# Will this change to a Trainium2 kernel pass its check?

The kernel runs 3 model parts in a row (unet, mamba780, pythia1b) on the 8 cores of one Trainium2 chip. It is written with Tile and Bass and kept as a source tree under src/, which a build step joins into one file. The check builds it, runs it in the instruction-level simulator with the race detector on, and compares the outputs with a reference. The source before the change passes.

## The change

~~~diff
--- a/src/loads.py
+++ b/src/loads.py
@@ -42,7 +42,9 @@
 def project(k):
     return 7, by_chunk(k.s.wmo, k.i["mamba780_w_o"][:, :], 3) + by_chunk(k.s.pup, k.i["pythia1b_w_up"][:, :], 8)
 def tail(k):
-    return 2, by_chunk(k.s.pk, k.i["pythia1b_w_k"][:, :], 2) + by_chunk(k.s.pv, k.i["pythia1b_w_v"][:, :], 2)
+    return 2, by_chunk(k.s.pk, k.i["pythia1b_w_k"][:, :], 2)
+def tail_out(k):
+    return 4, by_chunk(k.s.pv, k.i["pythia1b_w_v"][:, :], 2)
 def norm(k):
     return 6, cache(k.s.val, k.i["pythia1b_v_past"]) + by_chunk(k.s.po, k.i["pythia1b_w_o"][:, :], 2) + by_chunk(k.s.pdown, k.i["pythia1b_w_down"][:, :], 8)
 
--- a/src/mamba/intake.py
+++ b/src/mamba/intake.py
@@ -16,7 +16,6 @@
     mine = bass.ds(k.pid * OUT, OUT)
     nc.sync.dma_start(out=s.xres24[:], in_=k.y0d[CUT:T, mine])
     nc.sync.dma_start(out=s.xres[:], in_=k.y0d[0:T, mine].rearrange("(a p) c -> p a c", p=128))
-    nc.sync.dma_start(out=k.o[0][:, :], in_=k.y0d[:, 0:1280])
 def repeat(k):
     for n in range(2):
         for a in range(5):
--- a/src/mamba/output.py
+++ b/src/mamba/output.py
@@ -1,13 +1,14 @@
-from src.common import exchange
+from src.common import exchange, stream
 from src.common.types import OP, X
 from src.mamba.config import EPS, OUT, TAIL
 INNER = 3072
-def tail(k):
+def tail(k, loads):
     nc, s = k.nc, k.s
     with exchange.opened(k, [s.mg24all[:], s.ss24all[:]], 2) as cc:
         exchange.gather(k, cc, [(s.mg24all[:], s.mg24[:].rearrange("p n t -> p (n t)"), "R p f -> S p R f", None), (s.ss24all[:], s.ss24[:], "R p f -> S (R p) f", None)])
     done = {(k.pe, 2): [s.mg24all[:], s.ss24all[:], s.onesf[:], s.wmo[:]], (k.dve, 2): [s.y1t[:], s.r24[:], s.xres24[:], *k.whole(6, 7)], (k.pool, 1): [s.r24[:], s.mhalf[:]]}
     with k.tc.tile_critical(name="mamba_tail_out", done=done):
+        stream.issue(k, done, loads, [(k.pe, 1)])
         for c in range(24):
             m = nc.tensor.matmul(k.bank(6, TAIL, OUT), lhsT=s.mg24all[:, c // 3, TAIL * (c % 3) : TAIL * (c % 3) + TAIL], rhs=s.wmo[:, c, :], start=c == 0, stop=c == 23)
         m.then_inc(k.pe, 1)
--- a/src/pythia/heads.py
+++ b/src/pythia/heads.py
@@ -7,33 +7,34 @@
     def columns(n):
         w, e = (s.pq, s.pk, s.pv)[n // 2], n % 2
         for c in range(CHUNKS):
-            m = t.matmul(k.bank(6, 128, B, B * n), lhsT=w[:, c, 128 * e : 128 * e + 128], rhs=s.ha[:, c, :], start=c == 0, stop=c == CHUNKS - 1)
+            m = t.matmul(k.bank(6 if n < 4 else 4, 128, B, B * (n % 4)), lhsT=w[:, c, 128 * e : 128 * e + 128], rhs=s.ha[:, c, :], start=c == 0, stop=c == CHUNKS - 1)
         return m
     def hidden(tiles):
         for n in tiles:
             for c in range(CHUNKS):
                 m = t.matmul(k.bank(7, 128, B, B * n), lhsT=s.pup[:, c, 128 * n : 128 * n + 128], rhs=s.hm[:, c, :], start=c == 0, stop=c == CHUNKS - 1)
-        m.then_inc(k.pe, 1)
+        return m
     for n in range(4):
+        m = columns(n)
+    m.then_inc(k.pe, 1)
+    for n in (4, 5):
         m = columns(n)
     m.then_inc(k.pe, 1)
     t.wait_ge(k.dve, 1)
     t.matmul(k.bank(5, 128, 2 * B).rearrange("p (n b) -> p n b", b=B), lhsT=s.pswap[:], rhs=s.qkv[:, 0:4:2, :], start=True, stop=True).then_inc(k.pe, 1)
-    for n in (4, 5):
-        m = columns(n)
-    m.then_inc(k.pe, 1)
-    hidden(range(0, 4))
+    hidden(range(0, 4)).then_inc(k.pe, 1)
     t.wait_ge(k.dve, 4)
     for b in range(B):
         for e in range(2):
             m = t.matmul(k.bank(5, 128, 1, b), lhsT=s.kt[:, e, b, :], rhs=s.qb[:, e, b : b + 1], start=e == 0, stop=e == 1)
     m.then_inc(k.pe, 1)
+    hidden(range(4, 6))
     t.wait_ge(k.dve, 6)
     for e in range(2):
         t.matmul(k.bank(6, B, 1, S), lhsT=s.prod[:, e, :], rhs=s.onesf[:, 0:1], start=e == 0, stop=e == 1)
     t.wait_ge(k.dve, 7)
     t.matmul(k.bank(6, B, S), lhsT=s.st[:], rhs=s.identf[:], start=True, stop=True).then_inc(k.pe, 1)
-    hidden(range(4, 8))
+    hidden(range(6, 8)).then_inc(k.pe, 1)
     t.wait_ge(k.dve, 10)
     t.matmul(k.bank(5, 128, B), lhsT=s.pp[:, 0:S], rhs=s.ident[0:B, 0:B], start=True, stop=True)
     t.wait_ge(k.dve, 11)
@@ -53,15 +54,15 @@
         v.tensor_tensor(dst, src, s.vp[:, b0 : b0 + n].unsqueeze(2).broadcast_to([128, n, B]), OP.add).then_inc(k.dve, 1)
     v.wait_ge(k.pe, 1)
     biased(s.qkv[:, 0:4, :], 6, 0, 4, bq)
-    v.wait_ge(k.pe, 2)
+    v.wait_ge(k.pe, 3)
     v.tensor_scalar(s.rtmp[:], k.bank(5, 128, 2 * B).rearrange("p (n b) -> p n b", b=B), sin, None, OP.mult).then_inc(k.dve, 1)
     v.wait_ge(k.dve, 2)
     v.scalar_tensor_tensor(turned, turned, cos, s.rtmp[:], OP.mult, OP.add).then_inc(k.dve, 1)
     v.wait_ge(k.dve, 3)
     v.tensor_scalar(s.qb[:], s.qkv[:, 0:2, :], SCALE, None, OP.mult).then_inc(k.dve, 1)
     v.scalar_tensor_tensor(s.prod[:], s.qkv[:, 0:2, :], SCALE, s.qkv[:, 2:4, :], OP.mult, OP.mult).then_inc(k.dve, 1)
-    v.wait_ge(k.pe, 3)
-    biased(s.qkv[:, 4:6, :], 6, 4, 2, bq + 4)
+    v.wait_ge(k.pe, 2)
+    biased(s.qkv[:, 4:6, :], 4, 0, 2, bq + 4)
     v.wait_ge(k.pe, 5)
     v.tensor_copy(s.st[:], k.bank(5, 128, B)).then_inc(k.dve, 1)
     v.wait_ge(k.pe, 6)
@@ -84,7 +85,7 @@
     inner = [s.qkv[:], s.qb[:], s.prod[:], s.st[:], s.pp[:], s.dg[:], s.ptk[:], s.ident[:]]
     done = {(k.pe, 3): [s.pq[:], s.pk[:], s.pv[:], s.ha[:]], (k.pe, 7): [s.pup[:], s.hm[:]],
             (k.pe, 9): [s.pswap[:], s.identf[:], s.ones[:], s.onesf[:], s.kt[:], s.val[:], *inner, *k.whole(5)],
-            (k.dve, 15): [*inner, s.vp[:], s.rtmp[:], s.sm[:], s.pex[:], s.mixf[:], s.up[:], s.mixk[:], *k.whole(5, 6, 7)],
+            (k.dve, 15): [*inner, s.vp[:], s.rtmp[:], s.sm[:], s.pex[:], s.mixf[:], s.up[:], s.mixk[:], *k.whole(4, 5, 6, 7)],
             (k.act, 2): [s.hid[:], s.up[:], s.pex[:], s.sm[:], s.spare[:], s.mhalf[:]]}
     with k.tc.tile_critical(name="pythia_heads", done=done):
         tensor_engine(k)
--- a/src/pythia/intake.py
+++ b/src/pythia/intake.py
@@ -2,6 +2,7 @@
 from src.common import exchange, stream
 from src.common.types import OP
 from src.common.vectors import COLS
+from src.common.warm import busy
 from src.pythia.config import B, EPS
 def receive(k):
     s = k.s
@@ -12,7 +13,7 @@
     nc, s = k.nc, k.s
     v = nc.vector
     used = [s.yg[:], s.lst[:], s.lmv[:], s.pn[:], s.hwa[:], s.hwm[:], s.vp[:]]
-    done = {(k.pe, 1): [s.pn[:], s.ident[:]], (k.dve, 10): [s.ha[:]], (k.dve, 14): [s.hm[:], *used, *k.whole(5)], (k.pool, 1): [s.lmv[:], s.mhalf[:]]}
+    done = {(k.pe, 1): [s.pn[:], s.ident[:], s.ones[:], *k.whole(6)], (k.dve, 10): [s.ha[:]], (k.dve, 14): [s.hm[:], *used, *k.whole(5)], (k.pool, 1): [s.lmv[:], s.mhalf[:]]}
     with k.tc.tile_critical(name="pythia_norm", done=done):
         stream.issue(k, done, loads, [(k.dve, 1)])
         for c in range(3):
@@ -27,6 +28,7 @@
         nc.gpsimd.tensor_tensor(s.lmv[:, 3:4], s.lmv[:, 2:3], s.mhalf[0:B], OP.pow).then_inc(k.pool, 1)
         v.wait_ge(k.pool, 1)
         v.tensor_scalar(s.pn[:], s.yg[:, 0:1536], s.lmv[:, 0:1], s.lmv[:, 3:4], OP.subtract, OP.mult).then_inc(k.dve, 1)
+        busy(k, 16, 6)
         nc.tensor.wait_ge(k.dve, 7)
         for c in range(12):
             m = nc.tensor.matmul(k.bank(5, 128, B, B * c), lhsT=s.pn[:, 128 * c : 128 * c + 128], rhs=s.ident[0:B, 0:B], start=True, stop=True)
--- a/src/schedule.py
+++ b/src/schedule.py
@@ -35,7 +35,7 @@
     m_in.local_moves(k)
     m_tail.tail(k, loads.tail(k))
     gates.gate(k, 0)
-    m_out.tail(k)
+    m_out.tail(k, loads.tail_out(k))
     p_in.receive(k)
     cache.turn_keys(k, 6, 12, (6, 7))
     gates.gate(k, 1)
@@ -43,6 +43,7 @@
     gates.grams(k)
 def pythia(k):
     p_in.norm(k, loads.norm(k))
+    k.nc.sync.dma_start(out=k.o[0][:, :], in_=k.y0d[:, 0:1280])
     ssd.mix(k)
     heads.heads(k)
     p_in.residual(k)
~~~

## Review

The diff rewrites the matmul order, the semaphore counts and a bank index in src/pythia/heads.py, so that file is the first to open from its hunks. Which bank does each matmul of the tensor engine write there, and which count does each vector wait name before the change?

~~~text
$ cat -n src/pythia/heads.py | sed -n '1,80p'
1	from src.common.tables import ahead
2	from src.common.types import FN, OP, X
3	from src.common.vectors import COLS
4	from src.pythia.config import B, CHUNKS, S, SCALE, UP
5	def tensor_engine(k):
6	    s, t = k.s, k.nc.tensor
7	    def columns(n):
8	        w, e = (s.pq, s.pk, s.pv)[n // 2], n % 2
9	        for c in range(CHUNKS):
10	            m = t.matmul(k.bank(6, 128, B, B * n), lhsT=w[:, c, 128 * e : 128 * e + 128], rhs=s.ha[:, c, :], start=c == 0, stop=c == CHUNKS - 1)
11	        return m
12	    def hidden(tiles):
13	        for n in tiles:
14	            for c in range(CHUNKS):
15	                m = t.matmul(k.bank(7, 128, B, B * n), lhsT=s.pup[:, c, 128 * n : 128 * n + 128], rhs=s.hm[:, c, :], start=c == 0, stop=c == CHUNKS - 1)
16	        m.then_inc(k.pe, 1)
17	    for n in range(4):
18	        m = columns(n)
19	    m.then_inc(k.pe, 1)
20	    t.wait_ge(k.dve, 1)
21	    t.matmul(k.bank(5, 128, 2 * B).rearrange("p (n b) -> p n b", b=B), lhsT=s.pswap[:], rhs=s.qkv[:, 0:4:2, :], start=True, stop=True).then_inc(k.pe, 1)
22	    for n in (4, 5):
23	        m = columns(n)
24	    m.then_inc(k.pe, 1)
25	    hidden(range(0, 4))
26	    t.wait_ge(k.dve, 4)
27	    for b in range(B):
28	        for e in range(2):
29	            m = t.matmul(k.bank(5, 128, 1, b), lhsT=s.kt[:, e, b, :], rhs=s.qb[:, e, b : b + 1], start=e == 0, stop=e == 1)
30	    m.then_inc(k.pe, 1)
31	    t.wait_ge(k.dve, 6)
32	    for e in range(2):
33	        t.matmul(k.bank(6, B, 1, S), lhsT=s.prod[:, e, :], rhs=s.onesf[:, 0:1], start=e == 0, stop=e == 1)
34	    t.wait_ge(k.dve, 7)
35	    t.matmul(k.bank(6, B, S), lhsT=s.st[:], rhs=s.identf[:], start=True, stop=True).then_inc(k.pe, 1)
36	    hidden(range(4, 8))
37	    t.wait_ge(k.dve, 10)
38	    t.matmul(k.bank(5, 128, B), lhsT=s.pp[:, 0:S], rhs=s.ident[0:B, 0:B], start=True, stop=True)
39	    t.wait_ge(k.dve, 11)
40	    t.matmul(k.bank(5, 128, B, 32), lhsT=s.ones[0:B, :], rhs=s.dg[:], start=True, stop=True).then_inc(k.pe, 1)
41	    t.wait_ge(k.dve, 12)
42	    for b in range(B):
43	        for e in range(2):
44	            m = t.matmul(k.bank(6, 128, 1, B * e + b), lhsT=s.val[:, b, 128 * e : 128 * e + 128], rhs=s.ptk[:, b : b + 1], start=True, stop=True)
45	    m.then_inc(k.pe, 1)
46	def vector_engine(k):
47	    s, v = k.s, k.nc.vector
48	    bq, bu = COLS["b_q"][0], COLS["b_up"][0]
49	    cos, sin = (s.vp[:, COLS[n][0] : COLS[n][0] + 1] for n in ("cos", "sin"))
50	    turned = s.qkv[:, 0:4:2, :]
51	    def biased(dst, bank, n0, n, b0):
52	        src = k.bank(bank, 128, B * n, B * n0).rearrange("p (n b) -> p n b", b=B)
53	        v.tensor_tensor(dst, src, s.vp[:, b0 : b0 + n].unsqueeze(2).broadcast_to([128, n, B]), OP.add).then_inc(k.dve, 1)
54	    v.wait_ge(k.pe, 1)
55	    biased(s.qkv[:, 0:4, :], 6, 0, 4, bq)
56	    v.wait_ge(k.pe, 2)
57	    v.tensor_scalar(s.rtmp[:], k.bank(5, 128, 2 * B).rearrange("p (n b) -> p n b", b=B), sin, None, OP.mult).then_inc(k.dve, 1)
58	    v.wait_ge(k.dve, 2)
59	    v.scalar_tensor_tensor(turned, turned, cos, s.rtmp[:], OP.mult, OP.add).then_inc(k.dve, 1)
60	    v.wait_ge(k.dve, 3)
61	    v.tensor_scalar(s.qb[:], s.qkv[:, 0:2, :], SCALE, None, OP.mult).then_inc(k.dve, 1)
62	    v.scalar_tensor_tensor(s.prod[:], s.qkv[:, 0:2, :], SCALE, s.qkv[:, 2:4, :], OP.mult, OP.mult).then_inc(k.dve, 1)
63	    v.wait_ge(k.pe, 3)
64	    biased(s.qkv[:, 4:6, :], 6, 4, 2, bq + 4)
65	    v.wait_ge(k.pe, 5)
66	    v.tensor_copy(s.st[:], k.bank(5, 128, B)).then_inc(k.dve, 1)
67	    v.wait_ge(k.pe, 6)
68	    v.reduce_max(s.sm[:, 0:1], k.bank(6, B, S + 1), axis=X, negate=True).then_inc(k.dve, 1)
69	    v.wait_ge(k.act, 1)
70	    v.reciprocal(s.sm[:, 2:3], s.sm[:, 1:2]).then_inc(k.dve, 1)
71	    v.wait_ge(k.dve, 9)
72	    v.tensor_scalar(s.pp[:, 0 : S + 1], s.pex[:], s.sm[:, 2:3], None, OP.mult).then_inc(k.dve, 1)
73	    v.wait_ge(k.dve, 10)
74	    v.tensor_scalar(s.dg[:], s.ident[0:B, 0:B], s.pp[:, S : S + 1], None, OP.mult).then_inc(k.dve, 1)
75	    v.wait_ge(k.pe, 8)
76	    v.tensor_copy(s.ptk[:], k.bank(5, 128, B)).then_inc(k.dve, 1)
77	    v.tensor_tensor(s.mixf[:], s.qkv[:, 4:6, :], k.bank(5, 128, B, 32).unsqueeze(1).broadcast_to([128, 2, B]), OP.mult).then_inc(k.dve, 1)
78	    biased(s.up[:], 7, 0, UP, bu)
79	    v.wait_ge(k.pe, 9)
80	    v.wait_ge(k.dve, 13)
~~~

Lines 9 to 11 put all six column groups into bank 6 and lines 54 to 66 name the old counts; in the changed order the swap carries pe 3 and the v columns pe 2. Bank 4 (heads), bank 6 (busy), the pv load, y0d and the norm block are open. From the diff's names whole, busy, stream.issue and y0d: which lines of src define and use them?

~~~text
$ grep -rnE 'def (whole|bank|busy|issue|by_chunk|cache)\b|busy\(|whole\(|y0d|stream\.issue\(' src
src/main.py:25:    k.y0d = nc.dram_tensor("y0_rows", [512, 1536], BF)
src/mamba/gates.py:5:    done = {(k.pe, 1): [s.wz[:], s.xg[:]], (k.dve, 1): [s.rbc[:], *k.whole(2)], (k.act, 1): [s.gate[:], s.wtmp[:]]}
src/mamba/gates.py:16:    with k.tc.tile_critical(name="mamba_grams", done={(k.pe, 1): [s.bcall[:]], (k.act, 1): [s.gt[:], *k.whole(0)]}):
src/mamba/intake.py:15:    nc.sync.dma_start(out=k.y0d[:, 1280:1536], in_=k.y0d[:, 0:256])
src/mamba/intake.py:17:    nc.sync.dma_start(out=s.xres24[:], in_=k.y0d[CUT:T, mine])
src/mamba/intake.py:18:    nc.sync.dma_start(out=s.xres[:], in_=k.y0d[0:T, mine].rearrange("(a p) c -> p a c", p=128))
src/mamba/intake.py:19:    nc.sync.dma_start(out=k.o[0][:, :], in_=k.y0d[:, 0:1280])
src/mamba/output.py:9:    done = {(k.pe, 2): [s.mg24all[:], s.ss24all[:], s.onesf[:], s.wmo[:]], (k.dve, 2): [s.y1t[:], s.r24[:], s.xres24[:], *k.whole(6, 7)], (k.pool, 1): [s.r24[:], s.mhalf[:]]}
src/mamba/output.py:27:        done = {(k.pe, 3): [*(m[:] for m in x), s.wmo[:]], (k.pool, 1): [s.r2[:], s.mhalf[:]], (k.dve, 5): [s.ssall[:], s.r2[:], s.xres[:], *k.whole(0, 2, 4)]}
src/mamba/tail.py:10:    done = {(k.pe, 8): [*every, s.bcall[:], s.nsel[:], s.negmask[:], s.dtv[:], s.identf[:], *k.whole(0, 2, 4, 5, 6)], (k.act, 1): [s.ex24[:], *k.whole(4)],
src/mamba/tail.py:11:            (k.dve, 11): [s.mg24[:]], (k.dve, 13): [*every, s.sel[:], s.w24[:], s.gate24[:], s.skipv[:], s.vm[:], s.ss24[:], *k.whole(0, 2, 5, 6)]}
src/mamba/tail.py:13:        stream.issue(k, done, loads)
src/mamba/project.py:92:        done = {(k.pe, 24): [*x, s.sel5[:], s.wu[:], s.wz[:], s.wdb[:], s.dtap[:], s.btap[:], s.ones[:], s.identf[:], s.u[:], s.ub[:], s.sq[:], s.rt[:], s.xg[:], *k.whole(*range(8))],
src/mamba/project.py:93:                (k.act, 15): [s.bcl[:]], (k.act, 20): [*x, s.spare[:], s.act3[:], s.gate24[:], s.dtv[:], s.sq[:], s.rbc[:], s.dtc[:], s.mhalf[:], *k.whole(0, 2, 7)],
src/mamba/project.py:94:                (k.dve, 26): [*x, s.xg[:], s.gamf[:], s.u[:], s.ub[:], s.rem[:], s.run[:], s.parts[:], s.hi[:], s.rt[:], s.rbc[:], s.gate24[:], s.ones96[:], s.dtc[:], *k.whole(0, 4, 5, 6, 7)],
src/mamba/project.py:97:            stream.issue(k, done, loads, [(k.dve, 10)])
src/mamba/ssd.py:69:        done = {(k.pe, 15): [*inner, s.sel[:], s.nsel[:], s.parts[:], s.ident[:], s.negmask[:], s.vdt[:], s.ones[:]], (k.act, 9): [*inner, *k.whole(0, 2)],
src/mamba/ssd.py:70:                (k.dve, 16): [*inner, s.gt[:], s.act3[:], s.skipv[:], s.gate[:], s.vm[:], s.ssrow[:], *k.whole(4, 5, 6)]}
src/pythia/intake.py:15:    done = {(k.pe, 1): [s.pn[:], s.ident[:]], (k.dve, 10): [s.ha[:]], (k.dve, 14): [s.hm[:], *used, *k.whole(5)], (k.pool, 1): [s.lmv[:], s.mhalf[:]]}
src/pythia/intake.py:17:        stream.issue(k, done, loads, [(k.dve, 1)])
src/pythia/output.py:8:        done = {(k.pe, 1): [s.pdown[:], s.hid[:], s.po[:], s.mixk[:]], (k.dve, 1): [s.part[:], *k.whole(7)]}
src/pythia/output.py:25:        done = {(k.pe, 1): [s.fsum[:], s.identf[:]], (k.dve, 2): [s.parts8[:], s.fsum[:], s.res[:], s.xb[:], *k.whole(5)]}
src/pythia/cache.py:4:    done = {(k.pe, n): [s.kn[:], s.ident[:]], (k.act, n - n // 2): [s.kt[:], *k.whole(banks[0])], (k.dve, n // 2): [s.kt[:], *k.whole(banks[1])]}
src/pythia/heads.py:86:            (k.pe, 9): [s.pswap[:], s.identf[:], s.ones[:], s.onesf[:], s.kt[:], s.val[:], *inner, *k.whole(5)],
src/pythia/heads.py:87:            (k.dve, 15): [*inner, s.vp[:], s.rtmp[:], s.sm[:], s.pex[:], s.mixf[:], s.up[:], s.mixk[:], *k.whole(5, 6, 7)],
src/common/warm.py:2:    busy(k, n, bank).then_inc(k.pe, 1)
src/common/warm.py:3:def busy(k, n, bank):
src/common/kit.py:15:    def bank(self, b, rows=128, cols=512, at=0):
src/common/kit.py:18:    def whole(self, *numbers):
src/common/stream.py:3:def issue(k, done, loads, gate=()):
src/unet/proj.py:13:        done = {(k.pe, 2): [s.wos[:], s.wo0[:], s.wo1[:], s.mixs_all[:], s.mix0_all[:], s.mix1_all[:]], (k.pe, 5): [s.qsel[:], s.pb[:], s.ident[:], s.ones[:], *k.whole(6)],
src/unet/proj.py:14:                (k.dve, 1): [s.y0a[:]], (k.dve, 2): [s.y0b[:], s.x1a[:], s.x1b[:], s.uvec[:], *k.whole(0, 2)], (k.act, 3): [s.y0tok[:], s.pb[:], *k.whole(2, 4, 5)]}
src/unet/proj.py:18:                    busy(k, 12, 6)
src/unet/proj.py:51:    rows = k.y0d[:, 0:1280].rearrange("(a p) c -> p a c", p=128)
src/unet/intake.py:21:        used = [*constants(s), *k.whole(0, 2, 7)]
src/unet/intake.py:22:        done = {(k.pe, 5): [s.xt[:], s.vrow_u[:]], (k.pe, 6): [s.ident[:], s.ones[:], *k.whole(5)], (k.act, 3): [s.x0a[:], s.x0b[:], s.x0q[:]], (k.act, 4): [s.hla[:]], (k.act, 5): [s.hlb[:], s.spare[:], *used], (k.dve, 12): [*used, *k.whole(6)], (k.pool, 1): used}
src/unet/conv.py:44:        used = [*constants(s), *k.whole(0, 2, 7)]
src/unet/conv.py:46:                (k.pe, 10): [s.ident[:], s.ones[:], *k.whole(6)], (k.pool, 1): used}
src/unet/conv.py:52:            stream.issue(k, done, loads, [(k.pe, 3)])
src/unet/conv.py:56:            busy(k, 8, 6)
(50 lines in all)
~~~

The grep printed most of its 50 matches and placed issue at src/common/stream.py:3, busy at src/common/warm.py:3 and bank and whole at src/common/kit.py:15-18. The changed block in mamba/output.py calls stream.issue with gate (k.pe, 1). Which engine and queue does issue use, and does it claim the loaded tile or count into done?

~~~text
$ cat -n src/common/stream.py | sed -n '1,40p'
1	SLOTS = 16
2	DEPTH = 3
3	def issue(k, done, loads, gate=()):
4	    first, units = loads
5	    for sem, value in gate:
6	        k.nc.sync.wait_ge(sem, value)
7	    for n, (tensor, dst, src) in enumerate(units):
8	        if n >= DEPTH:
9	            k.nc.sync.wait_ge(k.ring[(first + n - DEPTH) % SLOTS], 16)
10	        k.nc.sync.dma_start(out=dst, in_=src).then_inc(k.ring[(first + n) % SLOTS], 16)
11	        done[(k.ring[(first + n) % SLOTS], 16)] = [tensor[:]]
12	def together(k, done, slot, tensor, parts, queue):
13	    for dst, src in parts:
14	        queue.dma_start(out=dst, in_=src).then_inc(k.small[slot], 16)
15	    done[(k.small[slot], 16 * len(parts))] = [tensor[:]]
16	def vectors(k, name, loads, more=(0, [])):
17	    done = {}
18	    with k.tc.tile_critical(name=name, done=done):
19	        issue(k, done, more)
20	        for slot, tensor, parts in loads:
21	            together(k, done, slot, tensor, parts, k.nc.sync)
22	def start(k, x, first, weights):
23	    done = {}
24	    with k.tc.tile_critical(name="first_loads", done=done):
25	        issue(k, done, x)
26	        for slot, tensor, parts in first:
27	            together(k, done, slot, tensor, parts, k.nc.scalar)
28	        issue(k, done, weights, [(k.small[slot], 16 * len(parts))])
~~~

The same grep left the operands of busy unseen; the diff now calls busy(k, 16, 6) in src/pythia/intake.py and adds ones and bank 6 to done under (k.pe, 1). Which tiles does busy read, which bank does it write, and does it wait or increment anything?

~~~text
$ cat -n src/common/warm.py | sed -n '1,20p'
1	def warm(k, n, bank):
2	    busy(k, n, bank).then_inc(k.pe, 1)
3	def busy(k, n, bank):
4	    for _ in range(n):
5	        m = k.nc.tensor.matmul(k.bank(bank), lhsT=k.s.ident[:], rhs=k.s.ones[:, 0:1].broadcast_to([128, 512]), start=True, stop=True)
6	    return m
~~~

The grep named src/common/kit.py:15-18 as the home of bank and whole, on which the new bank 4 entry in heads.py depends. Is a bank a fixed tile, and where are the semaphores pe, dve, act and pool allocated?

~~~text
$ cat -n src/common/kit.py | sed -n '1,60p'
1	import concourse.bass as bass
2	import numpy as np
3	class Kit:
4	    def __init__(self, tc, ins, outs, s, banks):
5	        self.tc, self.nc, self.i, self.o, self.s, self.banks = tc, tc.nc, ins, outs, s, banks
6	        self.pe, self.act, self.dve, self.pool = (tc.alloc_semaphore(n) for n in ("pe", "act", "dve", "pool"))
7	        self.ring = [tc.alloc_semaphore(f"load{n}") for n in range(16)]
8	        self.small = [tc.alloc_semaphore(f"small{n}") for n in range(8)]
9	        table = np.array([[1.0 - r % 2, r % 2] for r in range(8)], np.float32)
10	        self.halves = tc.nc.inline_tensor(table, name="half_of_pair")
11	    def read_index(self):
12	        nc = self.nc
13	        self.pid = nc.s_assert_within(nc.sync.partition_id(), 0, 7)
14	        self.pair = nc.s_assert_within((self.pid >> 1) * 64 + 1024, 1024, 1216)
15	    def bank(self, b, rows=128, cols=512, at=0):
16	        tensor, first = self.banks[b]
17	        return tensor[0:rows, first + at : first + at + cols]
18	    def whole(self, *numbers):
19	        return list({id(self.banks[b][0]): self.banks[b][0][:] for b in numbers}.values())
20	    def own(self, ap, n):
21	        cut = bass.ds(self.pid * n, n)
22	        return ap[cut] if ap.ndim == 1 else ap[:, cut]
23	    def low(self):
24	        return bass.ds(self.nc.s_assert_within(self.pid * 32 + 3072, 3072, 3296), 32)
25	    def own_row(self):
26	        return bass.ds(self.pid, 1)
27	    def shared(self, ap):
28	        cut = bass.ds(self.pair, 64)
29	        return ap[cut] if ap.ndim == 1 else ap[:, cut]
~~~

Lines 3 to 11 of stream.py keep loads on sync with ring slots, busy reads ident and ones, and whole merges banks that share a tensor; clearing between blocks was not shown. The pv load now starts inside mamba_tail_out. Where is pv placed, and where are the banks allocated?

~~~text
$ grep -rnE '\bpv\b|"(pv|pk|wmo|mg24all|ss24all|ones|ident)"|banks\b.*=|alloc|addr|offset|\bat\(|PSUM|psum' src
src/mamba/plan.py:4:    ("wmo", "w_mamba", 9216, (128, 24, 192), BF),
src/mamba/plan.py:45:    ("mg24all", "act", 30240, (128, 8, 72), BF),
src/mamba/plan.py:46:    ("ss24all", "act", 31392, (8, 24), F32),
src/pythia/plan.py:5:    ("pk", "w_pythia", 8192, (128, 16, 256), BF),
src/pythia/plan.py:6:    ("pv", "w_pythia", 16384, (128, 16, 256), BF),
src/pythia/cache.py:11:                m = nc.tensor.matmul(k.bank(banks[i % 2], 128, 128, 128 * q), lhsT=s.kn[:, 2 * g + q // 2, 128 * (q % 2) : 128 * (q % 2) + 128], rhs=s.ident[:], start=True, stop=True)
src/pythia/cache.py:13:            src = k.bank(banks[i % 2]).rearrange("p (q e s) -> p e q s", q=2, e=2)
src/pythia/heads.py:8:        w, e = (s.pq, s.pk, s.pv)[n // 2], n % 2
src/pythia/heads.py:85:    done = {(k.pe, 3): [s.pq[:], s.pk[:], s.pv[:], s.ha[:]], (k.pe, 7): [s.pup[:], s.hm[:]],
src/common/kit.py:5:        self.tc, self.nc, self.i, self.o, self.s, self.banks = tc, tc.nc, ins, outs, s, banks
src/common/kit.py:6:        self.pe, self.act, self.dve, self.pool = (tc.alloc_semaphore(n) for n in ("pe", "act", "dve", "pool"))
src/common/kit.py:7:        self.ring = [tc.alloc_semaphore(f"load{n}") for n in range(16)]
src/common/kit.py:8:        self.small = [tc.alloc_semaphore(f"small{n}") for n in range(8)]
src/common/arena.py:19:    nc.alloc_sbuf_tensor("slab_head", [P, 8], F32)
src/common/arena.py:21:    nc.alloc_sbuf_tensor("slab", [P, (TOTAL + 128) // 4], F32)
src/common/arena.py:23:    for name, zone, offset, shape, dtype in (row for plan in plans for row in plan):
src/common/arena.py:25:        assert offset % 32 == 0 and offset + width(shape, dtype) <= size, (name, offset, width(shape, dtype), size)
src/common/arena.py:26:        setattr(s, name, nc.alloc_sbuf_tensor_at(name, list(shape), dtype, offset=base + start + offset))
src/common/arena.py:31:        pair = nc.alloc_psum_tensor(f"bank{b}", [P, 1024], F32)
src/common/arena.py:33:    return out + [(nc.alloc_psum_tensor(f"bank{b}", [P, 512], F32), 0) for b in range(4, 8)]
src/common/consts.py:3:    ("ident", "const", 0, (128, 128), BF),
src/common/consts.py:5:    ("ones", "const", 768, (128, 128), BF),
src/build.py:89:            self.edits.append((n.lineno, n.col_offset, n.end_col_offset, new))
src/build.py:95:                self.edit(n.lineno, n.col_offset, n.id, new)
src/build.py:103:                        self.edits.append((a.lineno, a.col_offset, a.end_col_offset, f"{a.name} as {self.prefix}{short}"))
src/build.py:105:                        self.edits.append((a.lineno, a.col_offset, a.end_col_offset, f"{a.name}, {short} as {self.prefix}{short}"))
src/build.py:108:            self.edits.append((n.lineno, n.col_offset, n.end_col_offset, "global " + ", ".join(self.prefix + x for x in n.names)))
src/build.py:112:            self.edit(n.lineno, line.index(n.name.encode(), line.index(b"class " if isinstance(n, ast.ClassDef) else b"def ", n.col_offset) + 4), n.name, self.prefix + n.name)
src/loads.py:45:    return 2, by_chunk(k.s.pk, k.i["pythia1b_w_k"][:, :], 2) + by_chunk(k.s.pv, k.i["pythia1b_w_v"][:, :], 2)
~~~

The diff edits schedule.py around lines 35 to 46, moving the o[0] copy behind the norm and the pv load into the output tail. Which blocks stand, in order, between those points, and which of them come after the norm with bank 4 or bank 6 in their done lists printed above?

~~~text
$ cat -n src/schedule.py | sed -n '1,60p'
1	from src import loads
2	from src.common import consts, stream, vectors
3	from src.mamba import gates, intake as m_in, output as m_out, project as m_pr, ssd, steps, tail as m_tail
4	from src.pythia import cache, heads, intake as p_in, output as p_out
5	from src.unet import attention as u_at, conv, intake as u_in, proj, qkv as u_qkv
6	def run(k):
7	    with k.tc.manual_schedule():
8	        unet(k)
9	        mamba(k)
10	        pythia(k)
11	def unet(k):
12	    stream.start(k, loads.start(k), vectors.residues(k), loads.first(k))
13	    consts.first(k)
14	    consts.second(k)
15	    k.read_index()
16	    stream.vectors(k, "unet_biases", vectors.heads(k), loads.second(k))
17	    u_in.intake(k)
18	    conv.first(k, loads.conv0(k), consts.third)
19	    stream.vectors(k, "mamba_vectors", vectors.mamba(k))
20	    vectors.turn_heads(k)
21	    conv.second(k, loads.conv1(k))
22	    stream.vectors(k, "pythia_vectors", vectors.pythia(k))
23	    u_qkv.project(k, loads.qkv(k))
24	    u_at.attend(k, loads.scores(k), loads.keys(k))
25	    vectors.turn_mamba(k)
26	    steps.prepare(k)
27	    vectors.turn_pythia(k)
28	    m_in.prepare(k)
29	    proj.output(k)
30	    m_pr.taps(k)
31	    cache.turn_keys(k, 0, 6, (6, 7))
32	def mamba(k):
33	    proj.send_rows(k)
34	    m_pr.project(k, loads.project(k))
35	    m_in.local_moves(k)
36	    m_tail.tail(k, loads.tail(k))
37	    gates.gate(k, 0)
38	    m_out.tail(k)
39	    p_in.receive(k)
40	    cache.turn_keys(k, 6, 12, (6, 7))
41	    gates.gate(k, 1)
42	    gates.gate(k, 2)
43	    gates.grams(k)
44	def pythia(k):
45	    p_in.norm(k, loads.norm(k))
46	    ssd.mix(k)
47	    heads.heads(k)
48	    p_in.residual(k)
49	    m_out.everything(k)
50	    p_out.down(k)
51	    p_out.finish(k)
~~~

The plans give pv byte 16384 of w_pythia, and schedule.py line 46 puts ssd.mix, whose done holds bank 4, directly before heads; arena.py line 33 gives banks 4 to 7 tensors of their own. The diff leans on tile_critical and done in three blocks. Where does the library handle done and user semaphores around a critical block?

~~~text
$ grep -rnE 'tile_critical|critical.*(sem|clear|done)|done.*(sem|critical)|sem.*clear|clear.*sem' lib/concourse
(library or docs, not printed)
~~~

The grep over lib/concourse pointed to tile_rust.pyi, with tile_critical declared at line 849 and the kernel protocol semaphores at line 735. The clear of pe, dve and ring, and what a done entry must cover, remain open for the three edited blocks. What does the declaration promise about entry waits, done entries and clears?

~~~text
$ cat -n lib/concourse/tile_rust.pyi | sed -n '845,924p'
(library or docs, not printed)
~~~

The declaration showed only the parameters, among them done as a map from a semaphore and value to access patterns, and answered nothing on waits or clears. The pages in docs are a further source for the three edited blocks. What does docs say of done and of semaphores reused by later critical blocks?

~~~text
$ grep -rnE 'done=|`done`|alloc_semaphore|critical.*(clear|reset|engine)|(clear|reset).*critical' docs
(library or docs, not printed)
~~~

The grep pointed to docs/trainium-docs/programming-models/02-tile.md lines 118 to 173, where sections with done are described and values are said to count from the entry. Open hazards include the pe 3 entry in heads, the bank 6 and ones entry in the norm and the sync gate. What rules bind a done list and its user there?

~~~text
$ cat -n docs/trainium-docs/programming-models/02-tile.md | sed -n '116,176p'
(library or docs, not printed)
~~~

For sections with done=, 02-tile.md says that values count from section entry and that Tile makes body instructions wait for earlier users of their tensors. For bank 4, bank 6 and ones, the done entries set what later code waits for. Do other lines issue on sync, touch y0d or o[0] after the norm, or let the scalar engine wait on pe, whose steps heads renumbers?

~~~text
$ grep -rnE 'sync\.(dma|wait)|y0d\[|o\[0\]|(a|act|scalar)\.wait_ge\(k\.pe|\.sync\b.*queue' src
src/mamba/gates.py:21:        nc.scalar.wait_ge(k.pe, 1)
src/mamba/intake.py:15:    nc.sync.dma_start(out=k.y0d[:, 1280:1536], in_=k.y0d[:, 0:256])
src/mamba/intake.py:17:    nc.sync.dma_start(out=s.xres24[:], in_=k.y0d[CUT:T, mine])
src/mamba/intake.py:18:    nc.sync.dma_start(out=s.xres[:], in_=k.y0d[0:T, mine].rearrange("(a p) c -> p a c", p=128))
src/mamba/intake.py:19:    nc.sync.dma_start(out=k.o[0][:, :], in_=k.y0d[:, 0:1280])
src/mamba/intake.py:33:            k.nc.scalar.wait_ge(k.pe, i - 3)
src/mamba/output.py:45:        nc.sync.dma_start(out=k.o[1][128 * tt : 128 * tt + 128, :], in_=rows[tt])
src/mamba/tail.py:40:        a.wait_ge(k.pe, 1)
src/mamba/project.py:73:        a.wait_ge(k.pe, DONE[n])
src/mamba/project.py:77:    a.wait_ge(k.pe, 19)
src/mamba/project.py:81:    a.wait_ge(k.pe, 20)
src/mamba/ssd.py:34:        a.wait_ge(k.pe, D[h])
src/mamba/ssd.py:41:            a.wait_ge(k.pe, SS[n - 1])
src/pythia/intake.py:46:        nc.sync.dma_start(out=s.bsl[:, n, :], in_=k.i["pythia1b_" + name][:].unsqueeze(0).broadcast_to([B, 256]))
src/pythia/intake.py:47:    nc.sync.dma_start(out=s.xsl[:], in_=s.yg[:, bass.ds(k.pid * 256, 256)])
src/pythia/output.py:35:    nc.sync.dma_start(out=k.o[2][:, :], in_=s.out2[:])
src/pythia/cache.py:18:                nc.scalar.wait_ge(k.pe, i + 1)
src/common/stream.py:6:        k.nc.sync.wait_ge(sem, value)
src/common/stream.py:9:            k.nc.sync.wait_ge(k.ring[(first + n - DEPTH) % SLOTS], 16)
src/common/stream.py:10:        k.nc.sync.dma_start(out=dst, in_=src).then_inc(k.ring[(first + n) % SLOTS], 16)
src/unet/proj.py:27:            a.wait_ge(k.pe, 1)
src/unet/proj.py:43:            a.wait_ge(k.pe, 4)
src/unet/proj.py:47:            a.wait_ge(k.pe, 5)
src/unet/proj.py:51:    rows = k.y0d[:, 0:1280].rearrange("(a p) c -> p a c", p=128)
src/unet/conv.py:54:            a.wait_ge(k.pe, 5)
src/unet/conv.py:60:                a.wait_ge(k.pe, 7)
src/unet/attention.py:62:        a.wait_ge(k.pe, pe)
src/unet/attention.py:65:        a.wait_ge(k.pe, TURN[h])
src/unet/attention.py:69:            a.wait_ge(k.pe, S2[h][rt])
src/unet/attention.py:72:    a.wait_ge(k.pe, BACK["s"])
src/unet/qkv.py:22:        a.wait_ge(k.pe, 1)
src/unet/qkv.py:24:        a.wait_ge(k.pe, 2)
~~~

The grep showed no scalar wait on pe in heads.py, no o[0] writer except mamba/intake.py:19 and no indexed y0d access after the norm. No line read makes a hazard fire. Not read are heads.py past line 80 (apart from the lines in the diff and the greps), src/common/exchange.py, and the other placements in w_pythia. The question left is whether the check finds a fault in the six edited parts.

## Verdict

1. heads: the v columns move from bank 6 to bank 4 and swap counts with the pswap matmul. The order is now columns 0 to 3 at pe 1, v columns at pe 2, pswap at pe 3, hidden 0 to 3 at pe 4. Counts 5 to 9 keep their places. The vector engine waits for pe 3 before reading bank 5 and pe 2 before bank 4, where offset 0 and width 2B match the writes. The (k.pe, 3) entry still covers pv.
2. Bank 4: arena.py:33 gives it its own tensor. ssd.py:70 releases it at dve 16, and 02-tile.md:153 makes the body wait for that; the new entry at dve 15 guards m_out.everything. This hazard weighs most, and it comes out closed.
3. Norm: busy writes bank 6 and reads ident and ones (warm.py:5). The wait that Tile adds in the body for earlier users of bank 6 covers turn_keys (cache.py:4); the later pe 1 matmul on the same engine covers its end.
4. pv load: slots 4 and 5 follow from first = 4. The sync wait for pe 1 is met by the first matmul group. Loading later shortens the life of pv; the gate also holds the sync engine until pe 1 (stream.py:5-6). A cycle through exchange.py is unread and open, but unlikely.
5. o[0]: the copy moves later; the grep shows no later y0d write by index.
6. Unread: heads.py after line 80, apart from the lines in the diff and the greps; the grep shows no scalar wait on pe there.

Forecast: passes.

## The check

~~~text
tile_stack_unet_mamba780_pythia1b.py: 35 modules, 1558 lines
Relative error of output 0 in the simulator: 3.061e-03
Relative error of output 1 in the simulator: 4.607e-03
Relative error of output 2 in the simulator: 5.397e-03
1 passed
~~~

## What the pass rests on

The check passed with three outputs inside tolerance, so the forecast held, though the pass shows no cause. In the changed heads.py the pswap matmul counts as pe 3 and the v columns as pe 2, so the count before the bank 5 read decides. Does the check fail when that vector wait keeps its old value of 2?

The vector wait for pe 3 guards the read of bank 5 into rtmp. In the changed order pe 2 is reached by the v columns, before the tensor engine waits for dve 1 and runs the pswap matmul into bank 5. With the old value 2, the read can start right after the first bias addition, while pswap, released by that same addition at dve 1, may still be writing. Nothing then orders the write before the read, so the race detector should report a RaceCondition on bank 5.

~~~diff
--- a/src/pythia/heads.py
+++ b/src/pythia/heads.py
@@ -54,7 +54,7 @@
         v.tensor_tensor(dst, src, s.vp[:, b0 : b0 + n].unsqueeze(2).broadcast_to([128, n, B]), OP.add).then_inc(k.dve, 1)
     v.wait_ge(k.pe, 1)
     biased(s.qkv[:, 0:4, :], 6, 0, 4, bq)
-    v.wait_ge(k.pe, 3)
+    v.wait_ge(k.pe, 2)
     v.tensor_scalar(s.rtmp[:], k.bank(5, 128, 2 * B).rearrange("p (n b) -> p n b", b=B), sin, None, OP.mult).then_inc(k.dve, 1)
     v.wait_ge(k.dve, 2)
     v.scalar_tensor_tensor(turned, turned, cos, s.rtmp[:], OP.mult, OP.add).then_inc(k.dve, 1)
~~~

A data race: the race detector likely raises RaceCondition on bank 5, between the pswap matmul of the tensor engine and the vector tensor_scalar that writes rtmp in pythia_heads.

~~~text
tile_stack_unet_mamba780_pythia1b.py: 35 modules, 1558 lines
E   concourse.bass_interp.WorkerRaceCondition: Worker process crashed during simulation: 1 (exit code 1), 2 (exit code 1), 3 (exit code 1), 4 (exit code 1), 5 (exit code 1), 6 (exit code 1), 7 (exit code 1), 8 (exit code 1)
E   Worker 1 raised bass_rust.PsumBankConflict: PSUM bank conflict (core 0): DVE READ(bank5) and the earlier PE WRITE(bank5) both use PSUM bank 5, partitions 0-31, and nothing orders them: the earlier instruction is PE instruction #1307 and engine DVE is only synchronized with PE instructions through #1306. Two engines may not access one 2048-byte PSUM bank within the same 32-partition quadrant at the same time, reads included and whether or not their bytes overlap (here partitions 0-127 on PE and 0-127 on DVE): the bank is one single-ported RAM per partition and the hardware does not arbitrate. On trn2 the NEFF runs to completion and NRT reports TRAINIUM_NC_ERROR_TYPE_PSUM_COLLISION (NRT_EXEC_COMPLETED_WITH_ERR, code 1004), a colliding read can return corrupted data and a colliding Activation or DVE write is mostly dropped; measured for every pairing of a PE write, an Activation read or write and a DVE read or write in one block, clean across quadrants and across banks. Order the two with a semaphore wait, or put them on different banks. (neuron-cc's scheduler fences such pairs, in 
E   Prior Instruction I-2691 :  PE Matmult wait:S[dve]>=140 out=[dt.float32@bank5_set:[[512, 128], [1, 48]]] in=[dt.float32@timed_kernel/qkv_257_set:[[144, 128], [48, 2], [1, 24]], dt.float32@timed_kernel/pswap_105_set:[[128, 128], [1, 128]]] start_tensor_calc=True stop_tensor_calc=True tile_size=(128, 128) tile_position=(0, 0)  update:S[pe]++1 layer=timed_kernel
E   Current Instruction I-2930 : DVE TensorScalarPtr wait:S[pe]>=135 out=[dt.float32@timed_kernel/rtmp_259_set:[[48, 128], [1, 48]]] in=[dt.float32@bank5_set:[[512, 128], [1, 48]], dt.float32@timed_kernel/vp_121_set+79:[[80, 128], [1, 1]]] op0=AluOpType.mult reverse0=False op1=AluOpType.bypass reverse1=False apply_transpose=False is_tensor_scalar_addr=False is_scalar_tensor_tensor=False is_tensor_tensor_scan=False negate_second_output=False  update:S[dve]++1 layer=timed_kernel
E   Prior WRITE AP: PhysicalAccessPattern(ap=[[512, 128], [1, 48]], offset=0, dtype=dt.float32, dynamic_ap_info=None, memref='bank5', memsetref='bank5_set', shape_register=None, bass_ap=None)
E   Current READ AP: PhysicalAccessPattern(ap=[[512, 128], [1, 48]], offset=0, dtype=dt.float32, dynamic_ap_info=None, memref='bank5', memsetref='bank5_set', shape_register=None, bass_ap=None)
E   Prior Instruction Traceback:
E     File "test_sim_stack_unet_mamba780_pythia1b.py", line 1161, in test_tile_stack_unet_mamba780_pythia1b
E       _rtest()
E     File "test_sim_stack_unet_mamba780_pythia1b.py", line 867, in test_tile_stack_unet_mamba780_pythia1b
E       _ret = tile_stack_unet_mamba780_pythia1b_kernel(tc, ins, outs)
E     File "src/main.py:27, in tile_stack_unet_mamba780_pythia1b_kernel
E       schedule__run(k)
E     File "src/schedule.py:10, in schedule__run
E       schedule__pythia(k)
E     File "src/schedule.py:48, in schedule__pythia
E       pythia_heads__heads(k)
E     File "src/pythia/heads.py:91, in pythia_heads__heads
E       pythia_heads__tensor_engine(k)
E     File "src/pythia/heads.py:24, in pythia_heads__tensor_engine
E       t.matmul(k.bank(5, 128, 2 * pythia_config__B).rearrange("p (n b) -> p n b", b=pythia_config__B), lhsT=s.pswap[:], rhs=s.qkv[:, 0:4:2, :], start=True, stop=True).then_inc(k.pe, 1)
E   Current Instruction Traceback:
E     File "test_sim_stack_unet_mamba780_pythia1b.py", line 1161, in test_tile_stack_unet_mamba780_pythia1b
E       _rtest()
E     File "test_sim_stack_unet_mamba780_pythia1b.py", line 867, in test_tile_stack_unet_mamba780_pythia1b
E       _ret = tile_stack_unet_mamba780_pythia1b_kernel(tc, ins, outs)
E     File "src/main.py:27, in tile_stack_unet_mamba780_pythia1b_kernel
E       schedule__run(k)
E     File "src/schedule.py:10, in schedule__run
E       schedule__pythia(k)
E     File "src/schedule.py:48, in schedule__pythia
E       pythia_heads__heads(k)
E     File "src/pythia/heads.py:92, in pythia_heads__heads
E       pythia_heads__vector_engine(k)
E     File "src/pythia/heads.py:58, in pythia_heads__vector_engine
E       v.tensor_scalar(s.rtmp[:], k.bank(5, 128, 2 * pythia_config__B).rearrange("p (n b) -> p n b", b=pythia_config__B), sin, None, common_types__OP.mult).then_inc(k.dve, 1)
E   (The other workers' errors are in this exception's `raised`, and on stderr.)
1 failed
~~~

## Why

In src/pythia/heads.py the change lets the v columns count as pe 2 and the pswap matmul into bank 5 as pe 3, where before pswap was pe 2. The vector wait before the tensor_scalar that reads bank 5 into rtmp rose with it from 2 to 3, and the check passed. With only that wait set back to 2, it failed: worker 1 reported that nothing orders the vector read of bank 5 and the pswap write, PE instruction #1307, since DVE was synchronized only through #1306. The runs do not isolate the move to bank 4, the busy matmuls, the regrouped hidden matmuls, the later pv load or the later output copy.

In these runs the vector read of bank 5 into rtmp held where its pe wait named the count that pswap reaches, and failed where it named one less.

Read before the verdict: src/pythia/heads.py:1-80, src/common/stream.py:1-40, src/common/warm.py:1-20, src/common/kit.py:1-60, src/schedule.py:1-60, lib/concourse/tile_rust.pyi:845-924, docs/trainium-docs/programming-models/02-tile.md:116-176.
